# Will this change to a Trainium2 kernel pass its check?

The kernel runs 4 model parts in a row (aimv2, gmlpb, mamba370, rnnt) on the 8 cores of one Trainium2 chip. It is written with Tile and Bass and kept as a source tree under src/, which a build step joins into one file. The check builds it, runs it in the instruction-level simulator with the race detector on, and compares the outputs with a reference. The source before the change passes.

## The change

~~~diff
--- a/src/aimv2/attention.py
+++ b/src/aimv2/attention.py
@@ -22,37 +22,50 @@
     def exp(self):
         self.p, self.pt = self.env.tile("att_p"), self.env.tile("att_pt")
         self.env.nc.scalar.activation(out=self.p[:], in_=self.s[:, :T], func=ACT.Exp, bias=self.bias, accum_out=self.total)
-    def turn(self, h):
-        nc, self.ps = self.env.nc, self.env.bank(self.t_banks[h], [128, 8, 128], BF16)
-        for j in range(HALF):
-            nc.tensor.transpose(out=self.ps[:, j, :], in_=self.p[:, 128 * (HALF * h + j) : 128 * (HALF * h + j + 1)], identity=self.env.consts.ident[:])
-        (nc.vector.tensor_copy if h else nc.scalar.copy)(out=self.pt[:, HALF * h : HALF * h + HALF, :], in_=self.ps[:, :HALF, :])
+    def turn(self):
+        nc, self.ps = self.env.nc, [self.env.bank(b, [128, 8, 128], BF16) for b in self.t_banks]
+        for h, ps in enumerate(self.ps):
+            for j in range(HALF):
+                nc.tensor.transpose(out=ps[:, j, :], in_=self.p[:, 128 * (HALF * h + j) : 128 * (HALF * h + j + 1)], identity=self.env.consts.ident[:])
+            nc.vector.tensor_copy(out=self.pt[:, HALF * h : HALF * h + HALF, :], in_=ps[:, :HALF, :])
     def values(self):
-        nc, self.o = self.env.nc, self.env.tile("att_o")
-        o = self.ps[:, HALF : HALF + 2, :].rearrange("p a b -> p (a b)").bitcast(F32)
+        nc = self.env.nc
+        self.acc = self.ps[1][:, HALF : HALF + 2, :].rearrange("p a b -> p (a b)").bitcast(F32)
         for j in range(TILES):
-            nc.tensor.matmul(o, self.pt[:, j, :], self.qkv.v[:, j, :], start=j == 0, stop=j == TILES - 1)
-        nc.vector.reciprocal(out=self.inv, in_=self.total)
-        nc.vector.tensor_scalar(out=self.o[:], in0=o, scalar1=self.inv, scalar2=None, op0=ALU.mult)
+            nc.tensor.matmul(self.acc, self.pt[:, j, :], self.qkv.v[:, j, :], start=j == 0, stop=j == TILES - 1)
+    def inverse(self):
+        self.env.nc.vector.reciprocal(out=self.inv, in_=self.total)
+    def divide(self):
+        self.o = self.env.tile("att_o")
+        self.env.nc.scalar.activation(out=self.o[:], in_=self.acc, func=ACT.Copy, scale=self.inv)
+    def turn_back(self, bank):
+        self.back = bank[:, HALF + 2, :]
+        self.env.nc.tensor.transpose(out=self.back, in_=self.o[:], identity=self.env.consts.ident[:])
     def emit(self):
-        ps = self.ps[:, HALF + 2, :]
-        self.env.nc.tensor.transpose(out=ps, in_=self.o[:], identity=self.env.consts.ident[:])
-        self.env.nc.scalar.copy(out=self.out, in_=ps.rearrange("p (c n) -> p c n", c=self.out.shape[1]))
+        self.env.nc.scalar.copy(out=self.out, in_=self.back.rearrange("p (c n) -> p c n", c=self.out.shape[1]))
 def pipelined(env, qkv, mix, tiles):
     blocks = [Block(env, qkv, mix, i, 3 * (n % 2), (6, 7)) for n, i in enumerate(tiles)]
-    blocks[0].scores()
-    blocks[0].top_of_row()
+    for b in blocks[:2]:
+        b.scores()
+        b.top_of_row()
+    blocks[0].exp()
+    qkv.finish()
     for n, b in enumerate(blocks):
-        b.exp()
         if n + 1 < len(blocks):
-            blocks[n + 1].scores()
-            blocks[n + 1].top_of_row()
+            blocks[n + 1].exp()
+        b.turn()
+        if n:
+            blocks[n - 1].turn_back(b.ps[0])
+        if n + 2 < len(blocks):
+            blocks[n + 2].scores()
+            blocks[n + 2].top_of_row()
+        b.values()
+        b.inverse()
         if n:
             blocks[n - 1].emit()
-        b.turn(0)
-        b.turn(1)
-        b.values()
-    blocks[-1].emit()
+        b.divide()
+    b.turn_back(b.ps[1])
+    b.emit()
 def in_background(env, qkv, mix, tiles):
     for i in tiles:
         b = Block(env, qkv, mix, i, 4, (7, 7))
@@ -61,11 +74,13 @@
         yield
         b.exp()
         yield
-        b.turn(0)
-        b.turn(1)
+        b.turn()
         yield
         b.values()
+        b.inverse()
+        b.divide()
         yield
+        b.turn_back(b.ps[1])
         b.emit()
         yield
 
--- a/src/aimv2/norm_in.py
+++ b/src/aimv2/norm_in.py
@@ -31,9 +31,9 @@
     def turn(self):
         self.ps = []
         for xn in self.xn:
-            ps = self.banks.tile([128, DK, 128], BF16)
+            ps, dims = self.banks.tile([128, DK, 128], BF16), xn[:].rearrange("t (p k) -> t k p", k=DK)
             for k in range(DK):
-                self.env.nc.tensor.transpose(out=ps[:, k, :], in_=xn[:, 128 * k : 128 * k + 128], identity=self.env.consts.ident[:])
+                self.env.nc.tensor.transpose(out=ps[:, k, :], in_=dims[:, k, :], identity=self.env.consts.ident[:])
             self.ps.append(ps)
     def store(self, pair):
         for j, ps in enumerate(self.ps):
@@ -45,17 +45,20 @@
         warm(env, 14)
         for n in range(pairs):
             self.squares(n)
+            qkv.store()
             if n:
                 self.store(n - 1)
             self.scale(n)
             self.turn()
-            if n == 0:
+            if n == 1:
                 qkv.fold()
             if n < 2:
                 warm(env, 5)
             qkv.after_pair(n - 1)
         self.store(pairs - 1)
+        qkv.store()
         qkv.after_pair(pairs - 1)
+        qkv.store()
 def own_x(env, part):
     xo, x, pid = env.tile(f"x_own_{part}"), env.ins["aimv2_x"], env.pid
     for at, n, base in {"ab": ((0, A, 0), (A, B, B0)), "c": ((0, C, C0),)}[part]:
--- a/src/aimv2/plan.py
+++ b/src/aimv2/plan.py
@@ -6,6 +6,8 @@
         "x": Buf([128, 1024], BF16, "start", "a_norm", 10),
         "xn": Buf([128, 1024], BF16, "a_norm", "a_norm", 4),
         "x_sq": Buf([128, 1024], BF16, "a_norm", "a_norm", 2),
+        "g_a16": Buf([128, DK], BF16, "start", "a_norm"),
+        "g_a": Buf([128, DK], F32, "start", "a_norm"),
         "x_rs": Buf([128, 2], F32, "start", "a_norm", 4),
         "hT": Buf([128, DK, T], BF16, "a_norm", "a_oproj"),
         "w_qkv": Buf([128, 3, DK, E], BF16, "start", "a_oproj"),
@@ -47,5 +49,5 @@
         }
         for half in range(2):
             b[f"y0_{part}{half}"] = Buf([n, 512], BF16, "g_in" if part == "ab" else "r_in", "end")
-    return b | vectors.bufs("aimv2", 16, "start", "a_norm", "m_in")
+    return b | vectors.bufs("aimv2", 8, "start", "a_att", "m_in")
 
--- a/src/aimv2/qkv.py
+++ b/src/aimv2/qkv.py
@@ -1,21 +1,29 @@
 from src.aimv2.config import DK, E, SCALE
 from src.common.env import ACT, ALU
 class Qkv:
-    def __init__(self, env, vec):
-        self.env, self.vec = env, vec
+    def __init__(self, env):
+        self.env, self.waiting = env, []
         self.hT, self.w = env.tile("hT"), env.tile("w_qkv")
         self.qT, self.kT, self.v = (env.tile(n) for n in ("qT", "kT", "v"))
         self.banks = env.banks([2, 3, 4, 5])
     def load(self, key):
-        self.env.stream.load(self.w[:, "qkv".index(key)], self.env.ins[f"aimv2_w_{key}"].rearrange("(k p) e -> p k e", p=128))
+        self.env.stream.load(self.w[:, "qkv".index(key)], self.env.ins[f"aimv2_w_{key}"].rearrange("(p k) e -> p k e", k=DK))
+    def load_gain(self):
+        self.gain16, self.gain = self.env.tile("g_a16"), self.env.tile("g_a")
+        self.env.stream.load(self.gain16[:], self.env.ins["aimv2_g_a"].rearrange("(p k) -> p k", k=DK))
     def fold(self):
+        self.env.nc.vector.tensor_copy(out=self.gain[:], in_=self.gain16[:])
         for k in range(DK):
-            self.env.nc.vector.tensor_scalar(out=self.w[:, :, k, :], in0=self.w[:, :, k, :], scalar1=self.vec.col("g_a", k), scalar2=None, op0=ALU.mult)
+            self.env.nc.vector.tensor_scalar(out=self.w[:, :, k, :], in0=self.w[:, :, k, :], scalar1=self.gain[:, k : k + 1], scalar2=None, op0=ALU.mult)
     def project(self, j, t0, n):
         nc, ps, dst = self.env.nc, self.banks.tile([128, 512]), (self.qT, self.kT)[j]
         for k in range(DK):
             nc.tensor.matmul(ps[:, :n], self.w[:, j, k, :], self.hT[:, k, t0 : t0 + n], start=k == 0, stop=k == DK - 1)
-        nc.scalar.activation(out=dst[:, t0 : t0 + n], in_=ps[:, :n], func=ACT.Copy, scale=1.0 if j else SCALE)
+        self.waiting.append((dst[:, t0 : t0 + n], ps[:, :n], 1.0 if j else SCALE))
+    def store(self):
+        for out, ps, scale in self.waiting:
+            self.env.nc.scalar.activation(out=out, in_=ps, func=ACT.Copy, scale=scale)
+        self.waiting = []
     def value(self, tiles):
         nc, ps = self.env.nc, self.banks.tile([128, 4, E])
         for c, i in enumerate(tiles):
@@ -26,15 +34,17 @@
         if pair == 1:
             self.project(1, 0, 512)
         if pair == 2:
-            self.value(range(4))
             self.project(0, 0, 512)
         if pair == 3:
             self.project(1, 512, 512)
         if pair == 4:
             self.project(1, 1024, 256)
-            self.project(0, 512, 256)
-            self.value(range(4, 8))
-            self.value(range(8, 10))
+    def finish(self):
+        for tiles in (range(4), range(4, 8), range(8, 10)):
+            self.value(tiles)
+        self.project(0, 512, 256)
+        self.store()
     def query_c(self):
         self.project(0, 768, 512)
+        self.store()
 
--- a/src/aimv2/stages.py
+++ b/src/aimv2/stages.py
@@ -11,16 +11,17 @@
 class Aimv2:
     def __init__(self, env):
         self.env, ins = env, env.ins
-        self.vec = Vectors(env, "aimv2", [("g_a", ins["aimv2_g_a"], 128), ("g_m", ins["aimv2_g_m"], 128)])
-        self.qkv, self.mlp = Qkv(env, self.vec), Mlp(env)
+        self.vec = Vectors(env, "aimv2", [("g_m", ins["aimv2_g_m"], 128)])
+        self.qkv, self.mlp = Qkv(env), Mlp(env)
     def attend(self):
         env, qkv = self.env, self.qkv
         norm = NormIn(env, qkv)
         norm.load([0, 1])
-        self.vec.load()
-        for key, tiles in (("k", (2, 3)), ("v", (4, 5)), ("q", (6, 7, 8, 9))):
+        qkv.load_gain()
+        for key, tiles in (("k", (2, 3)), ("q", (4, 5)), ("v", (6, 7, 8, 9))):
             qkv.load(key)
             norm.load(tiles)
+        self.vec.load()
         env.load_pid()
         own = {"ab": own_x(env, "ab")}
         self.mlp.load_up(0, 1)
@@ -28,9 +29,9 @@
         env.stream.load(self.w_o[:], env.ins["aimv2_w_o"].rearrange("(k p) d -> p k d", p=128))
         own["c"] = own_x(env, "c")
         self.mlp.load_up(1, 3)
-        self.vec.turn(7)
         norm.run()
         pipelined(env, qkv, self.mix, PARTS["ab"][1])
+        self.vec.turn(7)
         self.xT = {"ab": own_xT(env, "ab", own["ab"], 6), "c": own_xT(env, "c", own["c"], 7)}
     def cross(self):
         env, got = self.env, self.env.tile("got_ab")
~~~

## Review

The change alters attention, input norm, projection and plan files of aimv2. Which files does src/ hold, so that the memory plan, the banks and the schedule can be opened?

~~~text
$ wc -l src/*
    1 src/NAME
   70 src/aimv2/attention.py
   11 src/aimv2/config.py
   16 src/aimv2/emit.py
   51 src/aimv2/mlp.py
   47 src/aimv2/mlp_tp.py
   70 src/aimv2/norm_in.py
   21 src/aimv2/oproj.py
   50 src/aimv2/plan.py
   39 src/aimv2/qkv.py
   69 src/aimv2/stages.py
  206 src/build.py
   48 src/common/arena.py
   15 src/common/background.py
   27 src/common/consts.py
   22 src/common/env.py
   14 src/common/exchange.py
   24 src/common/norms.py
   16 src/common/shards.py
   12 src/common/stream.py
    6 src/common/tables.py
   15 src/common/tokens.py
   23 src/common/vectors.py
    4 src/common/warm.py
    4 src/gmlpb/config.py
   14 src/gmlpb/out.py
   52 src/gmlpb/params.py
   36 src/gmlpb/plan.py
   30 src/gmlpb/project.py
   22 src/gmlpb/spatial.py
   39 src/gmlpb/stages.py
    6 src/main.py
    9 src/mamba370/config.py
    9 src/mamba370/conv.py
   19 src/mamba370/decay.py
   10 src/mamba370/emit.py
   59 src/mamba370/mix.py
   19 src/mamba370/norm_in.py
   30 src/mamba370/out.py
   58 src/mamba370/params.py
   40 src/mamba370/plan.py
   35 src/mamba370/project.py
   48 src/mamba370/stages.py
    5 src/rnnt/config.py
   19 src/rnnt/drive.py
   10 src/rnnt/emit.py
   34 src/rnnt/mlp.py
   26 src/rnnt/params.py
   26 src/rnnt/plan.py
   34 src/rnnt/recur.py
   13 src/rnnt/stages.py
   60 src/schedule.py
 1643 total
~~~

The listing named src/aimv2/attention.py with 70 lines. Which banks and tiles do scores, exp and the Block constructor use before the change, and how is each slot obtained?

~~~text
$ cat -n src/aimv2/attention.py | sed -n '1,70p'
1	from src.aimv2.config import CHUNKS, E, T, TILES
2	from src.common.arena import BF16, F32
3	from src.common.env import ACT, ALU, AX
4	from src.common.tokens import A, B0, C0
5	HALF = TILES // 2
6	def owner_view(mix, tile):
7	    t0 = 128 * tile
8	    n, col, t0 = (64, 0, t0) if t0 < B0 else (32, A, t0 - B0) if t0 < C0 else (64, 0, t0 - C0)
9	    return mix[:, t0 // n : (t0 + 128) // n, col : col + n]
10	class Block:
11	    def __init__(self, env, qkv, mix, i, s_bank, t_banks):
12	        self.env, self.qkv, self.i, self.out = env, qkv, i, owner_view(mix, i)
13	        self.s_bank, self.t_banks = s_bank, t_banks
14	    def scores(self):
15	        env, nc, qkv = self.env, self.env.nc, self.qkv
16	        self.s, st = env.bank(self.s_bank, [128, 1536]), env.tile("att_s")
17	        self.bias, self.total, self.inv = (st[:, j : j + 1] for j in range(3))
18	        for t0, n in CHUNKS:
19	            nc.tensor.matmul(self.s[:, t0 : t0 + n], qkv.qT[:, 128 * self.i : 128 * self.i + 128], qkv.kT[:, t0 : t0 + n], start=True, stop=True)
20	    def top_of_row(self):
21	        self.env.nc.vector.tensor_reduce(out=self.bias, in_=self.s[:, :T], axis=AX.X, op=ALU.max, negate=True)
22	    def exp(self):
23	        self.p, self.pt = self.env.tile("att_p"), self.env.tile("att_pt")
24	        self.env.nc.scalar.activation(out=self.p[:], in_=self.s[:, :T], func=ACT.Exp, bias=self.bias, accum_out=self.total)
25	    def turn(self, h):
26	        nc, self.ps = self.env.nc, self.env.bank(self.t_banks[h], [128, 8, 128], BF16)
27	        for j in range(HALF):
28	            nc.tensor.transpose(out=self.ps[:, j, :], in_=self.p[:, 128 * (HALF * h + j) : 128 * (HALF * h + j + 1)], identity=self.env.consts.ident[:])
29	        (nc.vector.tensor_copy if h else nc.scalar.copy)(out=self.pt[:, HALF * h : HALF * h + HALF, :], in_=self.ps[:, :HALF, :])
30	    def values(self):
31	        nc, self.o = self.env.nc, self.env.tile("att_o")
32	        o = self.ps[:, HALF : HALF + 2, :].rearrange("p a b -> p (a b)").bitcast(F32)
33	        for j in range(TILES):
34	            nc.tensor.matmul(o, self.pt[:, j, :], self.qkv.v[:, j, :], start=j == 0, stop=j == TILES - 1)
35	        nc.vector.reciprocal(out=self.inv, in_=self.total)
36	        nc.vector.tensor_scalar(out=self.o[:], in0=o, scalar1=self.inv, scalar2=None, op0=ALU.mult)
37	    def emit(self):
38	        ps = self.ps[:, HALF + 2, :]
39	        self.env.nc.tensor.transpose(out=ps, in_=self.o[:], identity=self.env.consts.ident[:])
40	        self.env.nc.scalar.copy(out=self.out, in_=ps.rearrange("p (c n) -> p c n", c=self.out.shape[1]))
41	def pipelined(env, qkv, mix, tiles):
42	    blocks = [Block(env, qkv, mix, i, 3 * (n % 2), (6, 7)) for n, i in enumerate(tiles)]
43	    blocks[0].scores()
44	    blocks[0].top_of_row()
45	    for n, b in enumerate(blocks):
46	        b.exp()
47	        if n + 1 < len(blocks):
48	            blocks[n + 1].scores()
49	            blocks[n + 1].top_of_row()
50	        if n:
51	            blocks[n - 1].emit()
52	        b.turn(0)
53	        b.turn(1)
54	        b.values()
55	    blocks[-1].emit()
56	def in_background(env, qkv, mix, tiles):
57	    for i in tiles:
58	        b = Block(env, qkv, mix, i, 4, (7, 7))
59	        b.scores()
60	        b.top_of_row()
61	        yield
62	        b.exp()
63	        yield
64	        b.turn(0)
65	        b.turn(1)
66	        yield
67	        b.values()
68	        yield
69	        b.emit()
70	        yield
~~~

The listing named src/common/arena.py with 48 lines. How does it place the buffers of the plan and the banks?

~~~text
$ cat -n src/common/arena.py | sed -n '1,48p'
1	from dataclasses import dataclass
2	from math import prod
3	from concourse import mybir
4	BF16, F32 = mybir.dt.bfloat16, mybir.dt.float32
5	LIMIT, BANK = 206 * 1024, 2048
6	@dataclass
7	class Buf:
8	    shape: list
9	    dtype: object
10	    born: str
11	    dies: str
12	    slots: int = 1
13	    @property
14	    def bytes(self):
15	        size = prod(self.shape[1:]) * (2 if self.dtype == BF16 else 4)
16	        return (size + 31) // 32 * 32 * self.slots
17	def place(bufs, stages):
18	    at, done = {}, []
19	    for name, b in sorted(bufs.items(), key=lambda kv: (-kv[1].bytes, kv[0])):
20	        lo, hi = stages.index(b.born), stages.index(b.dies)
21	        assert lo <= hi, name
22	        off = 0
23	        for o, size, l, h in sorted(done):
24	            if l <= hi and lo <= h and o < off + b.bytes and off < o + size:
25	                off = o + size
26	        at[name] = off
27	        done.append((off, b.bytes, lo, hi))
28	    top = max(o + s for o, s, _, _ in done)
29	    assert top <= LIMIT, f"SBUF plan needs {top} of {LIMIT} bytes"
30	    return at
31	class Arena:
32	    def __init__(self, env, stages, bufs):
33	        self.bufs, self.at, self.count = bufs, place(bufs, stages), {}
34	        self.sbuf, self.psum = env.pool("arena"), env.psum_pool("banks")
35	    def tile(self, name, shape=None):
36	        b, n = self.bufs[name], self.count.get(name, 0)
37	        self.count[name] = n + 1
38	        off = self.at[name] + b.bytes // b.slots * (n % b.slots)
39	        return self.sbuf.tile(list(shape or b.shape), b.dtype, offset=off, name=f"{name}_{n}")
40	    def bank(self, i, shape, dtype=F32):
41	        n = self.count[i] = self.count.get(i, 0) + 1
42	        return self.psum.tile(list(shape), dtype, offset=BANK * i, name=f"bank{i}_{n}")
43	class Banks:
44	    def __init__(self, arena, banks):
45	        self.arena, self.banks, self.n = arena, list(banks), 0
46	    def tile(self, shape, dtype=F32):
47	        self.n += 1
48	        return self.arena.bank(self.banks[(self.n - 1) % len(self.banks)], shape, dtype)
~~~

arena.py lines 40 to 42 make a new tile at 2048 bytes times the bank index; the new turn() creates both bank tiles before any transpose, while attention.py line 58 passes (7, 7). Hazard one: two live tiles in bank 7. Who runs in_background, and in which stage?

~~~text
$ cat -n src/aimv2/stages.py | sed -n '1,69p'
1	from src.aimv2.attention import in_background, pipelined
2	from src.aimv2.config import PARTS
3	from src.aimv2.emit import rows, send
4	from src.aimv2.mlp import Mlp
5	from src.aimv2.mlp_tp import MlpTp
6	from src.aimv2.norm_in import NormIn, own_x, own_xT
7	from src.aimv2.oproj import oproj
8	from src.aimv2.qkv import Qkv
9	from src.common.exchange import exchange
10	from src.common.vectors import Vectors
11	class Aimv2:
12	    def __init__(self, env):
13	        self.env, ins = env, env.ins
14	        self.vec = Vectors(env, "aimv2", [("g_a", ins["aimv2_g_a"], 128), ("g_m", ins["aimv2_g_m"], 128)])
15	        self.qkv, self.mlp = Qkv(env, self.vec), Mlp(env)
16	    def attend(self):
17	        env, qkv = self.env, self.qkv
18	        norm = NormIn(env, qkv)
19	        norm.load([0, 1])
20	        self.vec.load()
21	        for key, tiles in (("k", (2, 3)), ("v", (4, 5)), ("q", (6, 7, 8, 9))):
22	            qkv.load(key)
23	            norm.load(tiles)
24	        env.load_pid()
25	        own = {"ab": own_x(env, "ab")}
26	        self.mlp.load_up(0, 1)
27	        self.w_o, self.mix = env.tile("w_o"), env.tile("mix_ab")
28	        env.stream.load(self.w_o[:], env.ins["aimv2_w_o"].rearrange("(k p) d -> p k d", p=128))
29	        own["c"] = own_x(env, "c")
30	        self.mlp.load_up(1, 3)
31	        self.vec.turn(7)
32	        norm.run()
33	        pipelined(env, qkv, self.mix, PARTS["ab"][1])
34	        self.xT = {"ab": own_xT(env, "ab", own["ab"], 6), "c": own_xT(env, "c", own["c"], 7)}
35	    def cross(self):
36	        env, got = self.env, self.env.tile("got_ab")
37	        exchange(env, [(got[:], self.mix[:])], rearrange="R p S k -> S p R k")
38	        self.qkv.query_c()
39	        mix_c = env.tile("mix_c")
40	        env.background.add("c", in_background(env, self.qkv, mix_c, PARTS["c"][1]))
41	        env.background.add("c", self.rest_of_c(mix_c))
42	        env.background("c", 3)
43	        self.x2, self.h2, first = oproj(env, "ab", self.w_o, got, self.xT["ab"], self.vec, [0, 1], 2)
44	        env.stream.hold(first)
45	    def feed_forward(self):
46	        env = self.env
47	        env.y0T = self.mlp.run(self.h2, self.x2)
48	    def first_rows(self):
49	        self.env.y0_rows = rows(self.env, "ab", self.env.y0T, 0, 3)
50	        self.env.background.add("rest", self.rest())
51	    def rest(self):
52	        env = self.env
53	        send(env, "ab", env.y0_rows, 0, "bg")
54	        yield
55	        yield from self.mlp.project(1, 7)
56	        send(env, "ab", rows(env, "ab", env.y0T, 1, 7), 1, "bg")
57	        yield
58	    def rest_of_c(self, mix):
59	        env, got = self.env, self.env.tile("got_c")
60	        exchange(env, [(got[:], mix[:])], "bg", rearrange="R p S k -> S p R k")
61	        yield
62	        x2, h2, _ = oproj(env, "c", self.w_o, got, self.xT["c"], self.vec, [4, 5], 6)
63	        yield
64	        self.tp = MlpTp(env)
65	        self.tp.load()
66	        yield from self.tp.run(x2, h2)
67	        for half in range(2):
68	            send(env, "c", rows(env, "c", self.tp.y0T, half, 5), half, "bg")
69	            yield
~~~

stages.py line 40 runs in_background with the c part, so hazard one is live code; arena.py passes an explicit offset to the pool. Which pages and lines of docs/ speak of a tile with an offset, of an older tile that loses its bytes, or of release?

~~~text
$ grep -rnE 'offset=|overlap|releas|stale|another tensor' docs
(library or docs, not printed)
~~~

docs/SKILL.md line 167 pointed to further reading on offset tiles without its content. Which page of docs holds the rule, and at which lines?

~~~text
$ grep -rnE 'offset=N|same bytes|overlapping tile|older tile|earlier tile|`offset`' docs
(library or docs, not printed)
~~~

The searches pointed to docs/trainium-docs/programming-models/02-tile.md lines 29, 48 and 62 for overlapping offset tiles. What does Tile do when a tile is written, then a newer one on the same bytes, and when do its rules go by first write rather than creation?

~~~text
$ cat -n docs/trainium-docs/programming-models/02-tile.md | sed -n '24,80p'
(library or docs, not printed)
~~~

The stage code shows that the background c thread is driven by env.background. From where in the schedule is it stepped, and which engines keep a fixed order there?

~~~text
$ cat -n src/schedule.py | sed -n '1,60p'
1	from concourse import mybir
2	from src.aimv2 import plan as aimv2_plan
3	from src.aimv2.stages import Aimv2
4	from src.common import consts
5	from src.common.background import Background
6	from src.common.env import Env
7	from src.common.stream import Stream
8	from src.gmlpb import plan as gmlpb_plan
9	from src.gmlpb.stages import Gmlpb
10	from src.mamba370 import plan as mamba_plan
11	from src.mamba370.stages import Mamba
12	from src.rnnt import plan as rnnt_plan
13	from src.rnnt.stages import Rnnt
14	E = mybir.EngineType
15	STAGES = "start a_norm a_qkv a_att a_oproj a_mlp g_in g_spat g_out m_in m_mix m_out r_in r_rec r_mlp end".split()
16	def run(tc, ins, outs):
17	    bufs = consts.BUFS | aimv2_plan.bufs() | gmlpb_plan.bufs() | mamba_plan.bufs() | rnnt_plan.bufs()
18	    with Env(tc, ins, outs, STAGES, bufs) as env:
19	        env.stream, env.background = Stream(env), Background()
20	        bg = env.background
21	        with tc.manual_schedule(engines={E.PE, E.Activation, E.DVE, E.SP}):
22	            env.consts = consts.Consts(env)
23	            aimv2, gmlpb, mamba, rnnt = Aimv2(env), Gmlpb(env), Mamba(env), Rnnt(env)
24	            aimv2.attend()
25	            aimv2.cross()
26	            aimv2.mlp.load_up(3, 6)
27	            gmlpb.prm.load()
28	            gmlpb.prm.load_pos()
29	            aimv2.mlp.load_down(0)
30	            aimv2.feed_forward()
31	            mamba.prm.load()
32	            gmlpb.enter(aimv2.first_rows)
33	            bg("c", 5)
34	            gmlpb.prm.load_out()
35	            gmlpb.project()
36	            bg.add("m", mamba.prm.prepare())
37	            bg("c", 5)
38	            bg("m", 4)
39	            gmlpb.spatial()
40	            rnnt.prm.load()
41	            mamba.prm.load_out()
42	            bg.finish("m")
43	            bg("c", 5)
44	            gmlpb.finish()
45	            mamba.enter()
46	            gmlpb.emit()
47	            bg("c", 4)
48	            mamba.scan()
49	            for _ in mamba.prm.prepare_out():
50	                pass
51	            bg("c", 1)
52	            rnnt.prm.fetch("w_o", "w_mup", "w_mdown")
53	            aimv2.mlp.load_down(1)
54	            mamba.finish()
55	            bg("c", 1)
56	            bg.add("y2", mamba.rest())
57	            rnnt.recur()
58	            rnnt.finish()
59	            for name in ("rest", "c"):
60	                bg.finish(name)
~~~

The diff defers the projection copies into a waiting list. Which banks rotate in src/aimv2/qkv.py and in which order are they read before the change?

~~~text
$ cat -n src/aimv2/qkv.py | sed -n '1,39p'
1	from src.aimv2.config import DK, E, SCALE
2	from src.common.env import ACT, ALU
3	class Qkv:
4	    def __init__(self, env, vec):
5	        self.env, self.vec = env, vec
6	        self.hT, self.w = env.tile("hT"), env.tile("w_qkv")
7	        self.qT, self.kT, self.v = (env.tile(n) for n in ("qT", "kT", "v"))
8	        self.banks = env.banks([2, 3, 4, 5])
9	    def load(self, key):
10	        self.env.stream.load(self.w[:, "qkv".index(key)], self.env.ins[f"aimv2_w_{key}"].rearrange("(k p) e -> p k e", p=128))
11	    def fold(self):
12	        for k in range(DK):
13	            self.env.nc.vector.tensor_scalar(out=self.w[:, :, k, :], in0=self.w[:, :, k, :], scalar1=self.vec.col("g_a", k), scalar2=None, op0=ALU.mult)
14	    def project(self, j, t0, n):
15	        nc, ps, dst = self.env.nc, self.banks.tile([128, 512]), (self.qT, self.kT)[j]
16	        for k in range(DK):
17	            nc.tensor.matmul(ps[:, :n], self.w[:, j, k, :], self.hT[:, k, t0 : t0 + n], start=k == 0, stop=k == DK - 1)
18	        nc.scalar.activation(out=dst[:, t0 : t0 + n], in_=ps[:, :n], func=ACT.Copy, scale=1.0 if j else SCALE)
19	    def value(self, tiles):
20	        nc, ps = self.env.nc, self.banks.tile([128, 4, E])
21	        for c, i in enumerate(tiles):
22	            for k in range(DK):
23	                nc.tensor.matmul(ps[:, c, :], self.hT[:, k, 128 * i : 128 * i + 128], self.w[:, 2, k, :], start=k == 0, stop=k == DK - 1)
24	        nc.vector.tensor_copy(out=self.v[:, tiles[0] : tiles[-1] + 1, :], in_=ps[:, : len(tiles)])
25	    def after_pair(self, pair):
26	        if pair == 1:
27	            self.project(1, 0, 512)
28	        if pair == 2:
29	            self.value(range(4))
30	            self.project(0, 0, 512)
31	        if pair == 3:
32	            self.project(1, 512, 512)
33	        if pair == 4:
34	            self.project(1, 1024, 256)
35	            self.project(0, 512, 256)
36	            self.value(range(4, 8))
37	            self.value(range(8, 10))
38	    def query_c(self):
39	        self.project(0, 768, 512)
~~~

02-tile.md line 48 orders shared bytes by first write and last use, which suits bank 7 of hazard one. Hazard two: finish() writes banks 2, 3, 4 and 5 while block 1 holds bank 3 for a later exp. Does the tile list in config.py give part ab a block 1?

~~~text
$ cat -n src/aimv2/config.py | sed -n '1,11p'
1	from src.common.tokens import A, B, C
2	T, D, DK = 1280, 1024, 8
3	HEADS, E = 8, 128
4	HID, HT, TP = 2816, 22, 352
5	SCALE = 0.088388348
6	CHUNKS = [(0, 512), (512, 512), (1024, 256)]
7	TILES = T // 128
8	PARTS = {"ab": (A + B, range(0, 6)), "c": (C, range(6, 10))}
9	TP_TILES = [(0, 128), (128, 128), (256, 96)]
10	GROUP = 2
11	LOADS = [(0, 4), (4, 4), (8, 4), (12, 4), (16, 4), (20, 2)]
~~~

schedule.py line 21 puts PE, Activation, DVE and SP under manual_schedule. Which lines of 02-tile.md say whether those engines keep the written order and how a cycle of waits is reported?

~~~text
$ grep -rnE 'manual_schedule|Deadlock' docs/trainium-docs/programming-models/02-tile.md
(library or docs, not printed)
~~~

config.py line 8 gives part ab six blocks, so block 1 exists; by 02-tile.md line 184 each engine listed for the region issues in written order, and by line 206 the compile stops with a deadlock if nothing but a later instruction of the same engine frees the pool slot that an instruction needs. Does the build find the cycle of hazard two?

## Verdict

1. The change computes the scores of blocks 0 and 1, emits exp of block 0, then qkv.finish(), and only then exp of block 1.
2. Before, after_pair(4) (qkv.py 33 to 37) wrote its banks before pipelined wrote any score.
3. Bank count: Qkv rotates over 2, 3, 4, 5 (qkv.py 8; arena.py 46 to 48). The new after_pair projects once for each of pairs 1 to 4, taking 2, 3, 4, 5. finish() then takes 2, 3, 4 for the values and 5 for the query.
4. Block 1 starts at bank 3*(1%2)=3; 1536 F32 values are 6144 bytes, three banks of 2048: 3, 4, 5. Its last reader is exp, on scalar.
5. Cycle: value(range(4, 8)) on PE writes bank 3 and waits for exp of block 1. The query projection follows it on PE. The scalar copy in finish()'s store() waits for that projection, and stands ahead of exp of block 1 on scalar. schedule.py 21 fixes both orders; 02-tile.md 48 gives the slot rule; 206 gives the report for the case where an instruction's pool slot is freed by nothing but later work of its own engine, while this cycle runs over two engines. This weighs most and should fire.
6. Background bank 7: both tiles are created first, but waits go by first write (02-tile.md 48), and the first tile's copy is written before the second's transposes. Hazard one is closed.

Forecast: deadlock.

## The check

~~~text
tile_stack_aimv2_gmlpb_mamba370_rnnt.py: 50 modules, 1519 lines
E   concourse.bass_interp.DeadlockException: Deadlock detected!
E   Tile bank3_3_454 (needed by I-455, InstMatmult from src/aimv2/qkv.py:31) is waiting for a slot of tag 'offset=6144 bytes=2048 bufs=1 align_bytes=32' of pool 'banks' (bufs=1); live tiles on the bytes of that tag's free slots: bank3_2_411.
E   If tiles on the same bytes must be live at the same time, give one of them other bytes, for example with offset= or a larger ring window.
Core 0 deadlocked waiting for tile slot bank3_3_454 (space=PSUM, bytes=262144, tag=Some("offset=6144 bytes=2048 bufs=1 align_bytes=32_banks_98")) in I-455
(cores stuck: [0]; every core's waits and its program are in check.log)
1 failed
~~~

## Finding the cause

The build did find the cycle: bank3_3_454, written by qkv.py line 31, waits on live bank3_2_411. The finish() tiles could lie in banks 6 and 7, which attention takes at its first turn. What is the changed text of qkv.py?

~~~text
$ cat -n src/aimv2/qkv.py | sed -n '1,50p'
1	from src.aimv2.config import DK, E, SCALE
2	from src.common.env import ACT, ALU
3	class Qkv:
4	    def __init__(self, env):
5	        self.env, self.waiting = env, []
6	        self.hT, self.w = env.tile("hT"), env.tile("w_qkv")
7	        self.qT, self.kT, self.v = (env.tile(n) for n in ("qT", "kT", "v"))
8	        self.banks = env.banks([2, 3, 4, 5])
9	    def load(self, key):
10	        self.env.stream.load(self.w[:, "qkv".index(key)], self.env.ins[f"aimv2_w_{key}"].rearrange("(p k) e -> p k e", k=DK))
11	    def load_gain(self):
12	        self.gain16, self.gain = self.env.tile("g_a16"), self.env.tile("g_a")
13	        self.env.stream.load(self.gain16[:], self.env.ins["aimv2_g_a"].rearrange("(p k) -> p k", k=DK))
14	    def fold(self):
15	        self.env.nc.vector.tensor_copy(out=self.gain[:], in_=self.gain16[:])
16	        for k in range(DK):
17	            self.env.nc.vector.tensor_scalar(out=self.w[:, :, k, :], in0=self.w[:, :, k, :], scalar1=self.gain[:, k : k + 1], scalar2=None, op0=ALU.mult)
18	    def project(self, j, t0, n):
19	        nc, ps, dst = self.env.nc, self.banks.tile([128, 512]), (self.qT, self.kT)[j]
20	        for k in range(DK):
21	            nc.tensor.matmul(ps[:, :n], self.w[:, j, k, :], self.hT[:, k, t0 : t0 + n], start=k == 0, stop=k == DK - 1)
22	        self.waiting.append((dst[:, t0 : t0 + n], ps[:, :n], 1.0 if j else SCALE))
23	    def store(self):
24	        for out, ps, scale in self.waiting:
25	            self.env.nc.scalar.activation(out=out, in_=ps, func=ACT.Copy, scale=scale)
26	        self.waiting = []
27	    def value(self, tiles):
28	        nc, ps = self.env.nc, self.banks.tile([128, 4, E])
29	        for c, i in enumerate(tiles):
30	            for k in range(DK):
31	                nc.tensor.matmul(ps[:, c, :], self.hT[:, k, 128 * i : 128 * i + 128], self.w[:, 2, k, :], start=k == 0, stop=k == DK - 1)
32	        nc.vector.tensor_copy(out=self.v[:, tiles[0] : tiles[-1] + 1, :], in_=ps[:, : len(tiles)])
33	    def after_pair(self, pair):
34	        if pair == 1:
35	            self.project(1, 0, 512)
36	        if pair == 2:
37	            self.project(0, 0, 512)
38	        if pair == 3:
39	            self.project(1, 512, 512)
40	        if pair == 4:
41	            self.project(1, 1024, 256)
42	    def finish(self):
43	        for tiles in (range(4), range(4, 8), range(8, 10)):
44	            self.value(tiles)
45	        self.project(0, 512, 256)
46	        self.store()
47	    def query_c(self):
48	        self.project(0, 768, 512)
49	        self.store()
~~~

The message named the bank 3 tiles of Qkv and of block 1. Which lines of src/ take a bank by number, users of banks 6 and 7 around finish() among them?

~~~text
$ grep -rnE 'bank\(|banks\(|turn\([0-9]|own_xT\(|Block\(' src
src/aimv2/stages.py:34:        self.vec.turn(7)
src/aimv2/stages.py:35:        self.xT = {"ab": own_xT(env, "ab", own["ab"], 6), "c": own_xT(env, "c", own["c"], 7)}
src/aimv2/norm_in.py:12:        self.env, self.qkv, self.banks = env, qkv, env.banks([0, 1])
src/aimv2/norm_in.py:67:def own_xT(env, part, xo, bank):
src/aimv2/norm_in.py:69:    ps = env.bank(bank, [128, DK, rows], BF16)
src/aimv2/mlp.py:28:        env, nc, banks = self.env, self.env.nc, self.env.banks([0, 1, 2])
src/aimv2/mlp.py:43:        nc, acc = self.env.nc, self.env.bank(bank, [128, 4, N])
src/aimv2/mlp_tp.py:25:            ps = [env.bank(b, [128, CORES, C]) for b in (4, 5)]
src/aimv2/mlp_tp.py:33:        banks, part = env.banks([5, 6]), env.tile("part_c")
src/aimv2/mlp_tp.py:43:        ps = env.bank(4, [128, DK, C])
src/aimv2/attention.py:16:        self.s, st = env.bank(self.s_bank, [128, 1536]), env.tile("att_s")
src/aimv2/attention.py:26:        nc, self.ps = self.env.nc, [self.env.bank(b, [128, 8, 128], BF16) for b in self.t_banks]
src/aimv2/attention.py:47:    blocks = [Block(env, qkv, mix, i, 3 * (n % 2), (6, 7)) for n, i in enumerate(tiles)]
src/aimv2/attention.py:71:        b = Block(env, qkv, mix, i, 4, (7, 7))
src/aimv2/qkv.py:8:        self.banks = env.banks([2, 3, 4, 5])
src/aimv2/emit.py:7:    ps, y = env.bank(bank, [n, 4, 128], BF16), env.tile(f"y0_{part}{half}")
src/aimv2/oproj.py:9:        ps = env.bank(bank, [128, DK // 2, n])
src/aimv2/oproj.py:19:    rms_scale(env, env.bank(rms_bank, [128, n])[:], sq[:], rs[:], x2[:], DK, D)
src/common/warm.py:2:    ps = env.bank(bank, [128, 512])
src/common/arena.py:40:    def bank(self, i, shape, dtype=F32):
src/common/arena.py:48:        return self.arena.bank(self.banks[(self.n - 1) % len(self.banks)], shape, dtype)
src/common/vectors.py:18:        ps = self.env.bank(bank, [128, 128], BF16)
src/common/env.py:21:    def banks(self, banks):
src/gmlpb/params.py:32:        vec.turn(2)
src/gmlpb/params.py:37:        ps = env.bank(3, [P, 4])
src/gmlpb/params.py:42:        ps = env.bank(2, [1, MY])
src/gmlpb/params.py:48:            ps = env.bank(2 + t % 2, [128, T], BF16)
src/gmlpb/stages.py:17:        for _ in layer_norm(env, env.banks([0, 1]), h[:], env.y0T[:, :DK, :], tmp, DK, D):
src/gmlpb/project.py:6:    nc, banks = env.nc, env.banks([0, 1, 2, 3])
src/gmlpb/project.py:23:    nc, banks, u = env.nc, env.banks([0, 1, 2, 3]), env.tile("g_u")
src/gmlpb/out.py:10:    nc, y1, ps = env.nc, env.tile("y1"), env.bank(0, [N, D])
src/gmlpb/spatial.py:11:    accs = [(h, s0, n, at, env.bank(2 * h + j, [P, CORES, n])) for h in range(2) for j, (s0, n, at) in enumerate(((0, A, 0), (B0, B, A)))]
src/mamba370/params.py:31:        vec.turn(3)
src/mamba370/mix.py:14:            ps, n = self.env.bank(6 + b % 2, [128, T]), T - 128 * b
src/mamba370/mix.py:23:            ps = self.env.bank(6 + b % 2, [128, 2, 128], BF16)
src/mamba370/mix.py:42:        accs = [env.bank(c, [128, T]) for c in range(2)]
src/mamba370/norm_in.py:14:        ps, t = env.bank(bank, [128, DK, A], BF16), env.tile(name)
src/mamba370/decay.py:10:        ps = self.env.bank(0, [128, TILES, MYH])
src/mamba370/decay.py:16:        nc, ps = self.env.nc, self.env.bank(bank, [128, T])
src/mamba370/project.py:7:        self.env, self.prm, self.h, self.banks = env, prm, h_all, env.banks([1, 2, 3])
(51 lines in all)
~~~

The build message gives the waiting instruction I-455. Which lines of check.log show the instructions that hold block 1's tile bank3_2_411 and what stands ahead on scalar?

~~~text
$ grep -rnE 'bank3_2_411|attention.py:24|qkv.py:25|Activation' check.log
116:Core 0, ins I-515, InstActivation from src/aimv2/qkv.py:25 deadlocked waiting for instruction I-514, InstMatmult from src/aimv2/qkv.py:21 to complete in instruction I-515
117:Core 0, ins I-518, InstActivation from src/aimv2/attention.py:24 deadlocked waiting for instruction I-515, InstActivation from src/aimv2/qkv.py:25 to start in instruction I-518
242:Core 0, ins I-551, InstActivation from src/aimv2/attention.py:40 deadlocked waiting for instruction I-532, InstTensorCopy from src/aimv2/attention.py:30 to complete in instruction I-551
243:Core 0, ins I-551, InstActivation from src/aimv2/attention.py:40 deadlocked waiting for instruction I-529, InstMatmult from src/aimv2/attention.py:29 to complete in instruction I-551
244:Core 0, ins I-551, InstActivation from src/aimv2/attention.py:40 deadlocked waiting for instruction I-548, InstMatmult from src/aimv2/attention.py:35 to complete in instruction I-551
245:Core 0, ins I-551, InstActivation from src/aimv2/attention.py:40 deadlocked waiting for instruction I-530, InstMatmult from src/aimv2/attention.py:29 to complete in instruction I-551
246:Core 0, ins I-551, InstActivation from src/aimv2/attention.py:40 deadlocked waiting for instruction I-549, InstReciprocal from src/aimv2/attention.py:37 to complete in instruction I-551
247:Core 0, ins I-551, InstActivation from src/aimv2/attention.py:40 deadlocked waiting for instruction I-527, InstMatmult from src/aimv2/attention.py:29 to complete in instruction I-551
248:Core 0, ins I-551, InstActivation from src/aimv2/attention.py:40 deadlocked waiting for instruction I-531, InstMatmult from src/aimv2/attention.py:29 to complete in instruction I-551
249:Core 0, ins I-551, InstActivation from src/aimv2/attention.py:40 deadlocked waiting for instruction I-528, InstMatmult from src/aimv2/attention.py:29 to complete in instruction I-551
250:Core 0, ins I-551, InstActivation from src/aimv2/attention.py:40 deadlocked waiting for instruction I-518, InstActivation from src/aimv2/attention.py:24 to start in instruction I-551
251:Core 0, ins I-554, InstActivation from src/aimv2/attention.py:24 deadlocked waiting for instruction I-536, InstMatmult from src/aimv2/attention.py:19 to complete in instruction I-554
252:Core 0, ins I-554, InstActivation from src/aimv2/attention.py:24 deadlocked waiting for instruction I-538, InstTensorReduce from src/aimv2/attention.py:21 to complete in instruction I-554
253:Core 0, ins I-554, InstActivation from src/aimv2/attention.py:24 deadlocked waiting for instruction I-535, InstMatmult from src/aimv2/attention.py:19 to complete in instruction I-554
254:Core 0, ins I-554, InstActivation from src/aimv2/attention.py:24 deadlocked waiting for instruction I-537, InstMatmult from src/aimv2/attention.py:19 to complete in instruction I-554
255:Core 0, ins I-554, InstActivation from src/aimv2/attention.py:24 deadlocked waiting for instruction I-551, InstActivation from src/aimv2/attention.py:40 to start in instruction I-554
[cut]
~~~

check.log lines 116 and 117 show the scalar copy of qkv.py line 25 waiting for the projection, and the exp of attention.py line 24 waiting for that copy to start. The grep gives attention.py line 26 as the first taker of banks 6 and 7 after finish(). Does moving only finish() to these banks cure it?

The message names bank3_3_454, needed by the matmul of qkv.py line 31, and live bank3_2_411. The latter is the score tile of block 1 (attention.py lines 16 and 47: banks 3, 4 and 5). The change writes the scores of blocks 0 and 1, exp of block 0, then qkv.finish(), then exp of block 1. The four tiles of finish() rotate over banks 2, 3, 4, 5. On PE the second value tile waits for exp of block 1, and the query projection stands behind it. On scalar the copy I-515 waits for that projection, and exp I-518 waits for I-515 to start (check.log lines 116 and 117). The cycle was set off by placing qkv.finish() between the two scores and blocks[1].exp() while finish() still draws from the Qkv banks.

~~~diff
--- a/src/aimv2/qkv.py
+++ b/src/aimv2/qkv.py
@@ -40,10 +40,12 @@
         if pair == 4:
             self.project(1, 1024, 256)
     def finish(self):
+        early, self.banks = self.banks, self.env.banks([6, 7])
         for tiles in (range(4), range(4, 8), range(8, 10)):
             self.value(tiles)
         self.project(0, 512, 256)
         self.store()
+        self.banks = early
     def query_c(self):
         self.project(0, 768, 512)
         self.store()
~~~

The kernel likely builds and passes. The transposes of block 0 wait for the last value copy and the scalar copy, both of which stand ahead on their engines.

~~~text
tile_stack_aimv2_gmlpb_mamba370_rnnt.py: 50 modules, 1521 lines
Relative error of output 0 in the simulator: 3.546e-03
Relative error of output 1 in the simulator: 5.558e-03
Relative error of output 2 in the simulator: 7.279e-03
Relative error of output 3 in the simulator: 8.579e-03
1 passed
~~~

The fix was run again with one part left out at a time (lines of the changed kernel):
- src/aimv2/qkv.py:43: needed; without it: E   NameError: name 'early' is not defined
- src/aimv2/qkv.py:47: not needed, the check passes without it.

What is left of the fix, which passes:

~~~diff
--- a/src/aimv2/qkv.py
+++ b/src/aimv2/qkv.py
@@ -40,6 +40,7 @@
         if pair == 4:
             self.project(1, 1024, 256)
     def finish(self):
+        early, self.banks = self.banks, self.env.banks([6, 7])
         for tiles in (range(4), range(4, 8), range(8, 10)):
             self.value(tiles)
         self.project(0, 512, 256)
~~~

## Why

The changed pipelined() in attention.py writes the scores of blocks 0 and 1, exp of block 0, qkv.finish(), then exp of block 1. Block 1's scores (bank3_2_411) cover banks 3 to 5, and finish() drew from banks 2 to 5. On PE its second value tile, bank3_3_454, waited for that exp, with the query projection behind it; on scalar, copy I-515 waited for the projection, and exp I-518 for I-515 to start. The build deadlocked; with all four finish() tiles in banks 6 and 7 the check passed, which does not isolate banks 3, 4 and 5 from each other.

The order failed where finish() needed banks whose last reader was written behind its own scalar copy; it held where the same projections preceded the blocks' scores, as in the old source, or used banks 6 and 7.

Read before the verdict: src/aimv2/attention.py:1-70, src/common/arena.py:1-48, src/aimv2/stages.py:1-69, docs/trainium-docs/programming-models/02-tile.md:24-80, src/schedule.py:1-60, src/aimv2/qkv.py:1-39, src/aimv2/config.py:1-11.
